# Will this change to a Trainium2 kernel pass its check?

The kernel runs 3 model parts in a row (mamba780, stable3, mt5d) on the 8 cores of one Trainium2 chip. It is written with Tile and Bass and kept as a source tree under src/, which a build step joins into one file. The check builds it, runs it in the instruction-level simulator with the race detector on, and compares the outputs with a reference. The source before the change passes.

## The change

~~~diff
--- a/src/common/stream.py
+++ b/src/common/stream.py
@@ -7,7 +7,7 @@
         self.flight = DEPTH
     def enter(self, done):
         self.counts, self.done = [0] * DEPTH, done
-    def load(self, tensor, out, source):
+    def load(self, tensor, out, source, run=None):
         slot = self.issued % DEPTH
         sem = self.ring[slot]
         if self.counts[slot]:
@@ -15,7 +15,7 @@
         before = (self.issued - self.flight) % DEPTH
         if self.flight < DEPTH and self.counts[before]:
             self.nc.sync.wait_ge(self.ring[before], self.counts[before])
-        self.nc.sync.dma_start(out=out, in_=source).then_inc(sem, 16)
+        self.nc.sync.dma_start(out=out, in_=source, **({"max_dma_last_dim": run} if run else {})).then_inc(sem, 16)
         self.issued += 1
         self.counts[slot] += 16
         self.done[(sem, self.counts[slot])] = [tensor[:]]
--- a/src/schedule.py
+++ b/src/schedule.py
@@ -32,8 +32,9 @@
         m_load.weights(g, m, ins, at, at.pid)
         s_load.cache(g, s.k, ins["stable3_k_past"], range(1))
         s_vectors = g.stream.vectors("s_vectors", nc.sync, s_load.vectors(s, ins))
-        s_load.cache(g, s.k, ins["stable3_k_past"], range(1, 12))
-        s_load.projections(g, s, ins, range(0, 3))
+        s_load.cache(g, s.k, ins["stable3_k_past"], range(1, 6))
+        s_load.cache(g, s.k, ins["stable3_k_past"], range(6, 12), (0, 384, 640))
+        s_load.projections(g, s, ins, range(5))
         switch(g, LOG_EXP)
         at.ready = consts.build(g)
         at.cleared = links.clear(g, m)
@@ -62,10 +63,6 @@
         switch(g, LOG_EXP)
     x.deal(m.every[:].bitcast(INT32), m.mine[:].bitcast(INT32), "R p S c -> S p R c")
     with g.section("turn a"):
-        s_load.head_weights(g, s, ins, at.pid)
-        s_load.rest_weights(g, s, ins, at.pid)
-        for names, tiles in ((("w_q", "w_k", "w_v"), (t.wq, t.wk, t.wv)), (("w_ck", "w_cv", "w_cq"), (t.wck, t.wcv, t.wcq))):
-            t_load.heads(g, ins, at.pid, names, tiles)
         turns.turn("ADADADADADADADAD")
     with g.section("mamba out"):
         finish.finish(g, m, at)
@@ -79,15 +76,17 @@
         own = s_load.residual(g, s, m.y0, nc.gpsimd.partition_id())
         s_norm.stats(g, s, at, m.y0)
         warm(g, 2, 14, m.y0)
-        nc.sync.wait_ge(g.dve.sem, at.arrived)
-        weights = s_load.projections(g, s, ins, range(3, 5))
         s_norm.norm(g, s, at, m.y0)
         warm(g, 2, 6)
-        project.project(g, s, at, weights)
+        project.project(g, s, at)
         v_loads = s_load.cache(g, s.v, ins["stable3_v_past"], range(8))
         nc.sync.wait_ge(*own)
         nc.sync.wait_ge(g.pe.sem, at.h_read)
         v_loads += s_load.cache(g, s.v, ins["stable3_v_past"], range(8, 12))
+        s_load.head_weights(g, s, ins, at.pid)
+        for names, tiles in ((("w_q", "w_k", "w_v"), (t.wq, t.wk, t.wv)), (("w_ck", "w_cv", "w_cq"), (t.wck, t.wcv, t.wcq))):
+            t_load.heads(g, ins, at.pid, names, tiles)
+        s_load.rest_weights(g, s, ins, at.pid)
         values.clear(g, s, at)
         project.turn(g, s, at)
         project.product(g, s, at)
@@ -159,10 +158,11 @@
         cross_attention.mix(g, t, at)
         out.add(g, s.y_rest, s.x_rest, 2, mid, done)
     x.gather(every2, t.cmix[:], "R p t -> S p R t")
-    with g.section("clock b"):
-        warm(g, 7, 13)
     with g.section("cross out"):
+        done = out.multiply(g, s, s.wo_rest, 7, tail)
         halves = add_out.add_out(g, t, at, t.every2, t.wco, t.x1, t.x2)
+        out.add(g, s.y_rest, s.x_rest, 7, tail, done)
+    x.gather(t.rests[:], s.y_rest[:], "R p c -> S p R c")
     with g.section("forward"):
         g.stream.vectors("t_own", nc.sync, [(t.x2_own, t.x2_own[:], t.x2[:, bass.ds(at.pid * 96, 96)])], t.x2)
         t_norm.norm(g, t, at, t.x2, 2)
@@ -173,15 +173,12 @@
         forward.parts(g, t, at)
     x.deal(t.every3[:], t.parts[:], "R p S c -> S p R c")
     nc.sync.dma_start(out=by_core(outs[1][:, :768]), in_=t.x[:])
-    with g.section("last"):
-        done = out.multiply(g, s, s.wo_rest, 7, tail)
-        forward.finish(g, t)
-        out.add(g, s.y_rest, s.x_rest, 7, tail, done)
-    x.gather(t.last[:], t.y[:], "R p c -> S p R c")
-    x.gather(t.rests[:], s.y_rest[:], "R p c -> S p R c")
-    nc.sync.dma_start(out=by_core(outs[2][:, :]), in_=t.last[:])
     nc.sync.dma_start(out=by_core(outs[1][:, 768:1536]), in_=t.rests[:, :, :sc.MID_OUT])
     nc.sync.dma_start(out=by_core(outs[1][:, 1536:]), in_=t.rests[:, :, sc.MID_OUT:])
+    with g.section("last"):
+        forward.finish(g, t)
+    x.gather(t.last[:], t.y[:], "R p c -> S p R c")
+    nc.sync.dma_start(out=by_core(outs[2][:, :]), in_=t.last[:])
 def run(g, m, s, t, x, ins, outs):
     at = SimpleNamespace(pb={}, st={}, diag={}, powers={}, qb={})
     m.g_o = g.vectors.add(ins["mamba780_g_o"])
--- a/src/stable3/load.py
+++ b/src/stable3/load.py
@@ -14,14 +14,16 @@
         tile, tickets[i] = p.w[i], []
         for j, name in enumerate(("w_q", "w_k", "w_v")):
             rows = ins["stable3_" + name].rearrange("(p k) c -> p k c", k=c.KT)[:, c.GROUP * i:c.GROUP * (i + 1), :]
-            tickets[i].append(g.stream.load(tile, tile[:, j], rows))
+            tickets[i].append(g.stream.load(tile, tile[:, j], rows, run=256))
     return tickets
-def cache(g, tiles, source, loads=range(2 * c.PAIRS // c.IN_TILE)):
+def cache(g, tiles, source, loads=range(2 * c.PAIRS // c.IN_TILE), cuts=(0, c.ROW)):
     tickets = []
     for first in (c.IN_LOAD * i for i in loads):
         tile, at = tiles[first // c.IN_TILE][:].rearrange("p (m x) -> p m x", x=c.ROW), first % c.IN_TILE
         rows = source[2 * first:2 * (first + c.IN_LOAD)].rearrange("(m q) h (hi lo) e -> (q h hi) m (lo e)", q=2, lo=c.LOW)
-        tickets.append(g.stream.load(tiles[first // c.IN_TILE], tile[:, at:at + c.IN_LOAD, :], rows))
+        for a, b in zip(cuts, cuts[1:]):
+            ticket = g.stream.load(tiles[first // c.IN_TILE], tile[:, at:at + c.IN_LOAD, a:b], rows[:, :, a:b])
+        tickets.append(ticket)
     return tickets
 def head_weights(g, p, ins, pid):
     rows = ins["stable3_w_o"].rearrange("(k p) c -> p k c", p=c.HEAD)
--- a/src/stable3/project.py
+++ b/src/stable3/project.py
@@ -1,14 +1,11 @@
 from concourse import mybir
 from src.stable3 import config as c
 Act, Alu, Axis = mybir.ActivationFunctionType, mybir.AluOpType, mybir.AxisListType
-def project(g, p, at, tickets):
+def project(g, p, at):
     nc, pe, act, dve = g.nc, g.pe, g.act, g.dve
     nc.tensor.wait_ge(dve.sem, at.ht_dve)
     nc.tensor.wait_ge(act.sem, at.ht_act)
     for kt in range(c.KT):
-        if kt % c.GROUP == 0:
-            for ticket in tickets.get(kt // c.GROUP, ()):
-                nc.tensor.wait_ge(*ticket)
         tile = p.w[kt // c.GROUP]
         for i in range(3):
             last = nc.tensor.matmul(g.arena.bank(2 + i)[:c.B, :c.OWN], p.ht[:, kt, :], tile[:, i, kt % c.GROUP, :],
~~~

## Review

The change moves several loads in src/schedule.py, drops the ticket waits in project and moves the rest-projection work earlier. How does a stream load order slot counts, waits and the done table in src/common/stream.py?

~~~text
$ cat -n src/common/stream.py | sed -n '1,70p'
1	DEPTH = 8
2	class Stream:
3	    def __init__(self, tc):
4	        self.tc, self.nc = tc, tc.nc
5	        self.ring = [tc.alloc_semaphore(f"load{i}") for i in range(DEPTH)]
6	        self.counts, self.issued, self.done = [0] * DEPTH, 0, None
7	        self.flight = DEPTH
8	    def enter(self, done):
9	        self.counts, self.done = [0] * DEPTH, done
10	    def load(self, tensor, out, source):
11	        slot = self.issued % DEPTH
12	        sem = self.ring[slot]
13	        if self.counts[slot]:
14	            self.nc.sync.wait_ge(sem, self.counts[slot])
15	        before = (self.issued - self.flight) % DEPTH
16	        if self.flight < DEPTH and self.counts[before]:
17	            self.nc.sync.wait_ge(self.ring[before], self.counts[before])
18	        self.nc.sync.dma_start(out=out, in_=source).then_inc(sem, 16)
19	        self.issued += 1
20	        self.counts[slot] += 16
21	        self.done[(sem, self.counts[slot])] = [tensor[:]]
22	        return sem, self.counts[slot]
23	    def vectors(self, name, engine, loads, *sources):
24	        sem, count = self.tc.alloc_semaphore(name), 16 * len(loads)
25	        for _, out, source in loads:
26	            engine.dma_start(out=out, in_=source).then_inc(sem, 16)
27	        self.done[(sem, count)] = [t[:] for t in {id(t): t for t in [*sources, *(t for t, _, _ in loads)]}.values()]
28	        return sem, count
~~~

The previous lines give load's counts. Nothing yet shows where the tiles are placed. Which files exist in src?

~~~text
$ wc -l src/*
    1 src/NAME
  206 src/build.py
   31 src/common/arena.py
   10 src/common/clock.py
   29 src/common/consts.py
   12 src/common/exchange.py
    9 src/common/memory.py
    6 src/common/norms.py
   33 src/common/section.py
   28 src/common/stream.py
    3 src/common/tables.py
   22 src/common/vectors.py
   33 src/main.py
   10 src/mamba780/config.py
   58 src/mamba780/conv.py
   36 src/mamba780/decay.py
   19 src/mamba780/finish.py
   21 src/mamba780/gate.py
   35 src/mamba780/links.py
   28 src/mamba780/load.py
   41 src/mamba780/mix.py
   37 src/mamba780/norm.py
   35 src/mamba780/plan.py
   23 src/mt5d/add_out.py
   13 src/mt5d/config.py
   59 src/mt5d/cross_attention.py
   50 src/mt5d/forward.py
   19 src/mt5d/load.py
   57 src/mt5d/norm.py
   60 src/mt5d/own_attention.py
   36 src/mt5d/plan.py
   12 src/mt5d/prepare.py
   44 src/mt5d/source.py
  192 src/schedule.py
   27 src/stable3/config.py
   29 src/stable3/keys.py
   39 src/stable3/load.py
   18 src/stable3/masks.py
   50 src/stable3/norm.py
   14 src/stable3/out.py
   42 src/stable3/plan.py
   52 src/stable3/project.py
   25 src/stable3/queries.py
   29 src/stable3/scores.py
   41 src/stable3/softmax.py
   48 src/stable3/values.py
 1722 total
~~~

Stream.load waits on its own slot at lines 13-14 and records each load in the done table at line 21. What does src/common/section.py do with done at the entry and exit of a section?

~~~text
$ cat -n src/common/section.py | sed -n '1,33p'
1	class Count:
2	    def __init__(self, tc, name):
3	        self.sem, self.n = tc.alloc_semaphore(name), 0
4	    def up(self, instruction):
5	        instruction.then_inc(self.sem, 1)
6	        self.n += 1
7	        return self.n
8	class Program:
9	    def __init__(self, tc, arena, consts, vectors, stream):
10	        self.tc, self.nc, self.arena, self.consts, self.vectors, self.stream = tc, tc.nc, arena, consts, vectors, stream
11	        self.pe, self.act, self.dve, self.pool = (Count(tc, n) for n in ("pe", "act", "dve", "pool"))
12	        self.open = None
13	    def section(self, name):
14	        return Section(self, name)
15	    def finished(self, *tensors):
16	        for count in (self.pe, self.act, self.dve, self.pool):
17	            if count.n:
18	                self.open.done.setdefault((count.sem, count.n), []).extend(t[:] for t in tensors)
19	class Section:
20	    def __init__(self, program, name):
21	        self.program, self.done = program, {}
22	        self.guard = program.tc.tile_critical(name=name, done=self.done)
23	    def __enter__(self):
24	        p = self.program
25	        for count in (p.pe, p.act, p.dve, p.pool):
26	            count.n = 0
27	        p.open = self
28	        p.stream.enter(self.done)
29	        self.guard.__enter__()
30	        return self
31	    def __exit__(self, *error):
32	        self.program.open = None
33	        return self.guard.__exit__(*error)
~~~

The placement of tiles is still open. How does src/stable3/plan.py place wo_head, wo_rest, x_rest, y_rest, the w tiles and the k and v caches?

~~~text
$ cat -n src/stable3/plan.py | sed -n '1,42p'
1	from src.common.arena import BF16, F32
2	from src.stable3 import config as c
3	class Plan:
4	    def __init__(self, r):
5	        def take(region, name, shape, dtype):
6	            tensor = region.take("s_" + name, shape, dtype)
7	            setattr(self, name, tensor)
8	        keys, values, first, second, third = (x.again() for x in (r.keys, r.values, r.first, r.second, r.third))
9	        self.k = [keys.take(f"s_k{i}", [128, c.IN_TILE * c.ROW], BF16) for i in range(c.PAIRS // c.IN_TILE)]
10	        self.v = [values.take(f"s_v{i}", [128, c.IN_TILE * c.ROW], BF16) for i in range(c.PAIRS // c.IN_TILE)]
11	        self.w = [third.take(f"s_w{i}", [128, 3, c.GROUP, c.OWN], BF16) for i in range(c.KT // c.GROUP)]
12	        take(first, "wo_head", [c.HEAD, 32, c.HEAD_OUT], BF16)
13	        take(first, "wo_rest", [c.HEAD, 32, c.REST_OUT], BF16)
14	        take(r.values.again(49920), "h", [128, c.D], BF16)
15	        take(second, "every", [c.HEAD, 32 * c.B + 32], BF16)
16	        for name, shape, dtype in (
17	            ("gb", [128, 2, c.KT], BF16), ("gain", [128, 2, c.KT], F32), ("turn", [c.B, 2, 2 * c.ROT], BF16),
18	            ("sums", [128, 3], F32), ("weights", [128, 3], F32), ("mean", [128, 1], F32), ("sq", [128, 2], F32), ("var", [128, 1], F32), ("mean2", [128, 1], F32),
19	            ("log", [128, 1], F32), ("rstd", [128, 1], F32),
20	            ("ht", [128, c.KT, c.B], BF16), ("q", [c.B, c.HEADS, 2 * c.PAD + c.HEAD], BF16), ("k_new", [c.B, c.HEADS, c.HEAD], BF16), ("straight", [c.B, 2, c.HEADS, 2 * c.ROT], F32), ("swap", [c.B, 2, c.HEADS, 2, c.ROT], F32), ("k_raw", [c.B, c.HEADS, c.HEAD], F32),
21	            ("v_new", [c.B, c.OWN], BF16), ("s_new", [c.B, c.HEADS], F32),
22	            ("new", [128, c.THIRDS], F32), ("top", [128, c.THIRDS], F32), ("shift_by", [128, c.THIRDS], F32), ("total", [128, c.THIRDS], F32),
23	            ("p_new", [128, c.THIRDS], F32), ("inverse", [128, c.THIRDS], F32),
24	            ("by_seq", [c.B, 2, 16], F32),
25	            ("third", [c.B, c.THIRDS], F32),
26	            ("by_pair", [128, 16, 2], F32),
27	            ("by_head", [128, 2, 2], F32),
28	            ("by_side", [128, 2], F32),
29	            ("x_head", [c.B, c.HEAD_OUT], BF16), ("x_rest", [c.B, c.REST_OUT], BF16),
30	        ):
31	            take(r.rest, name, shape, dtype)
32	        work = r.third.again()
33	        for name, shape, dtype in (
34	            ("product", [c.B, c.HEADS, c.HEAD], F32), ("s_spread", [c.B, 2, 2, 16, 2], F32), ("qb", [128, 12, c.HEADS, c.B], BF16),
35	            ("mask", [128, c.LOW, 2, 16], F32), ("st", [128, c.THIRDS, c.SPAN], F32), ("e", [128, c.THIRDS, c.SPAN], BF16), ("p", [128, c.THIRDS, c.SPAN], BF16),
36	            ("pb", [128, c.THIRDS, c.LOW, c.IN_THIRD, 2 * c.HEADS], BF16), ("p_spread", [128, c.THIRDS, 32], F32),
37	            ("new_diag", [c.B, c.HEADS, c.B], BF16), ("mix", [c.HEAD, c.HEADS, c.B], BF16),
38	            ("y_head", [c.B, c.HEAD_OUT], BF16), ("y_rest", [c.B, c.REST_OUT], BF16),
39	        ):
40	            take(work, name, shape, dtype)
41	        self.spare = work
42	        self.gaps = [second, first, r.rest]
~~~

The project matmul lost its ticket waits. What is in the rest of src/stable3/project.py, including the waits of turn and product and the reads of w?

~~~text
$ cat -n src/stable3/project.py | sed -n '1,52p'
1	from concourse import mybir
2	from src.stable3 import config as c
3	Act, Alu, Axis = mybir.ActivationFunctionType, mybir.AluOpType, mybir.AxisListType
4	def project(g, p, at, tickets):
5	    nc, pe, act, dve = g.nc, g.pe, g.act, g.dve
6	    nc.tensor.wait_ge(dve.sem, at.ht_dve)
7	    nc.tensor.wait_ge(act.sem, at.ht_act)
8	    for kt in range(c.KT):
9	        if kt % c.GROUP == 0:
10	            for ticket in tickets.get(kt // c.GROUP, ()):
11	                nc.tensor.wait_ge(*ticket)
12	        tile = p.w[kt // c.GROUP]
13	        for i in range(3):
14	            last = nc.tensor.matmul(g.arena.bank(2 + i)[:c.B, :c.OWN], p.ht[:, kt, :], tile[:, i, kt % c.GROUP, :],
15	                                    start=kt == 0, stop=kt == c.KT - 1)
16	    at.qkv = pe.up(last)
17	    g.finished(p.ht, *p.w, *g.arena.pairs[1:3])
18	def turn(g, p, at):
19	    nc, pe, act, dve = g.nc, g.pe, g.act, g.dve
20	    nc.scalar.wait_ge(pe.sem, at.qkv)
21	    at.k_raw = act.up(nc.scalar.copy(p.k_raw[:].rearrange("p h e -> p (h e)"), g.arena.bank(3)[:c.B, :c.OWN]))
22	    act.up(nc.scalar.copy(p.v_new[:], g.arena.bank(4)[:c.B, :c.OWN]))
23	    nc.vector.wait_ge(pe.sem, at.qkv)
24	    at.turned = rotate(g, p, nc.vector, dve, g.arena.bank(2)[:c.B, :c.OWN].rearrange("p (h e) -> p h e", h=c.HEADS), p.q[:, :, c.PAD:c.PAD + c.HEAD], 0)
25	    g.finished(p.q, p.k_raw, p.v_new, p.turn, p.straight, p.swap, *g.arena.pairs[1:3])
26	def rotate(g, p, engine, count, source, out, i):
27	    shape = [c.B, c.HEADS, 2 * c.ROT]
28	    count.up(engine.tensor_tensor(p.straight[:, i], source[:, :, :2 * c.ROT], p.turn[:, 0, :].unsqueeze(1).to_broadcast(shape), Alu.mult))
29	    for s in range(2):
30	        sin = p.turn[:, 1, c.ROT * s:c.ROT * (s + 1)].unsqueeze(1).to_broadcast([c.B, c.HEADS, c.ROT])
31	        crossed = count.up(engine.tensor_tensor(p.swap[:, i, :, s, :], source[:, :, c.ROT * (1 - s):c.ROT * (2 - s)], sin, Alu.mult))
32	    count.up(engine.tensor_copy(out[:, :, 2 * c.ROT:], source[:, :, 2 * c.ROT:]))
33	    engine.wait_ge(count.sem, crossed)
34	    return count.up(engine.tensor_tensor(out[:, :, :2 * c.ROT], p.straight[:, i], p.swap[:, i].rearrange("p h s r -> p h (s r)"), Alu.add))
35	def product(g, p, at):
36	    nc, act, dve, pool = g.nc, g.act, g.dve, g.pool
37	    nc.gpsimd.wait_ge(act.sem, at.k_raw)
38	    turned = rotate(g, p, nc.gpsimd, pool, p.k_raw[:], p.k_new[:], 1)
39	    nc.gpsimd.wait_ge(pool.sem, turned)
40	    nc.gpsimd.wait_ge(dve.sem, at.turned)
41	    at.product = pool.up(nc.gpsimd.tensor_tensor(p.product[:], p.q[:, :, c.PAD:c.PAD + c.HEAD], p.k_new[:], Alu.mult))
42	    g.finished(p.q, p.k_raw, p.k_new, p.turn, p.straight, p.swap, p.product)
43	def spread(g, p, at):
44	    nc, dve = g.nc, g.dve
45	    nc.vector.wait_ge(g.pool.sem, at.product)
46	    summed = dve.up(nc.vector.tensor_reduce(p.s_new[:], p.product[:], Axis.X, Alu.add))
47	    nc.vector.wait_ge(dve.sem, summed)
48	    shape = [c.B, 2, 16, 2]
49	    new = p.s_new[:].rearrange("p (a l) -> p a l", a=2).unsqueeze(2).to_broadcast(shape)
50	    for q in range(2):
51	        at.s_spread = dve.up(nc.vector.tensor_tensor(p.s_spread[:, q], p.by_seq[:, q].unsqueeze(1).unsqueeze(3).to_broadcast(shape), new, Alu.mult))
52	    g.finished(p.product, p.s_new, p.s_spread, p.by_seq)
~~~

The tail product moves from the section last into cross out. Which banks and waits does src/stable3/out.py use in multiply and add?

~~~text
$ cat -n src/stable3/out.py | sed -n '1,14p'
1	from concourse import mybir
2	from src.stable3 import config as c
3	Alu = mybir.AluOpType
4	def multiply(g, p, weights, bank, cols):
5	    ps = g.arena.bank(bank)[:, :cols.stop - cols.start]
6	    for i in range(32):
7	        last = g.nc.tensor.matmul(ps, p.every[:, c.B * i:c.B * i + 128], weights[:, i, cols], start=i == 0, stop=i == 31)
8	    done = g.pe.up(last)
9	    g.finished(p.every, weights, g.arena.pairs[bank // 2])
10	    return done
11	def add(g, y, x, bank, cols, done):
12	    g.nc.vector.wait_ge(g.pe.sem, done)
13	    g.dve.up(g.nc.vector.tensor_tensor(y[:, cols], g.arena.bank(bank)[:c.B, :cols.stop - cols.start], x[:, cols], Alu.add))
14	    g.finished(y, x, g.arena.pairs[bank // 2])
~~~

In cross out the tail product now sits ahead of add_out. Which banks, marks and engines does src/mt5d/add_out.py use, and do they meet the tail product?

~~~text
$ cat -n src/mt5d/add_out.py | sed -n '1,23p'
1	from src.mt5d import config as c
2	def add_out(g, p, at, every, weights, x, total, tickets=()):
3	    nc, k, pe, act, dve = g.nc, g.consts, g.pe, g.act, g.dve
4	    flat = x[:] if len(x.shape) == 2 else x[:].rearrange("p r c -> p (r c)")
5	    ready = []
6	    for half in range(2):
7	        cols = slice(c.HALF * half, c.HALF * (half + 1))
8	        nc.tensor.matmul(g.arena.bank(4 + half)[:c.T, :c.HALF], k.ident[:c.T, :c.T], flat[:, cols], start=True, stop=False)
9	    for ticket in tickets:
10	        nc.tensor.wait_ge(*ticket)
11	    for half in range(2):
12	        cols = slice(c.HALF * half, c.HALF * (half + 1))
13	        ps = g.arena.bank(4 + half)[:c.T, :c.HALF]
14	        for r in range(8):
15	            last = nc.tensor.matmul(ps, every[:, c.T * r:c.T * r + c.T], weights[:, r, cols], start=False, stop=r == 7)
16	        done = pe.up(last)
17	        if not half:
18	            at.added = done
19	        count, engine, copy = (dve, nc.vector, nc.vector.tensor_copy) if half else (act, nc.scalar, nc.scalar.copy)
20	        engine.wait_ge(pe.sem, done)
21	        ready.append((count.sem, count.up(copy(total[:, cols], ps))))
22	    g.finished(every, weights, x, total, k.ident, g.arena.pairs[2])
23	    return ready
~~~

The plan places s_w and a work list that holds mask and qb in third, both by again(). What are the spans of the regions in src/common/memory.py?

~~~text
$ cat -n src/common/memory.py | sed -n '1,9p'
1	SIZE = 211968
2	SPANS = {
3	    "keys": (0, 61440),
4	    "values": (61440, 122976),
5	    "first": (122976, 147552),
6	    "second": (147552, 156864),
7	    "third": (156864, 195264),
8	    "rest": (195264, 211968),
9	}
~~~

The spans put third (bytes 156864 to 195264) apart from values, first and second. Where is tile_critical described in docs?

~~~text
$ grep -rnE 'tile_critical|max_dma_last_dim|MAX_DMA_LAST_DIM|manual_schedule' docs
(library or docs, not printed)
~~~

Without the ticket waits in project, the order of the w loads rests on what Tile adds around a section with done. How is a done list used, by 02-tile.md?

~~~text
$ cat -n docs/trainium-docs/programming-models/02-tile.md | sed -n '116,174p'
(library or docs, not printed)
~~~

By line 153 of 02-tile.md, code after a section with done that depends on how the body used a listed tile is held until the listed value, which can cover the w loads without tickets. Where are tiles listed as finished, and how does Pool wait in values.clear?

~~~text
$ grep -rnE '\.tensors|gpsimd\.wait_ge|finished\(p\.|finished\(\*|self\.cc|def (gather|deal)' src
src/stable3/norm.py:7:    nc.gpsimd.wait_ge(*ticket)
src/stable3/norm.py:10:    g.finished(p.turn, p.gain, p.gb)
src/stable3/queries.py:6:    g.finished(p.q)
src/stable3/queries.py:25:    g.finished(p.q, p.qb, k.ident, g.arena.pairs[0], g.arena.pairs[2])
src/stable3/masks.py:18:    g.finished(p.by_seq, p.third, p.by_pair, p.by_head, p.by_side, p.weights, k.ident32)
src/stable3/values.py:6:    nc.gpsimd.wait_ge(pe.sem, at.qkv)
src/stable3/values.py:9:    g.finished(p.pb, p.every)
src/stable3/values.py:22:    g.finished(p.p_spread, p.by_pair, p.p_new, p.by_head, p.new_diag, k.ident32, g.arena.pairs[3])
src/stable3/values.py:38:    g.finished(p.pb, *p.v[2 * n:2 * n + 2], g.arena.pairs[2])
src/stable3/values.py:48:    g.finished(p.v_new, p.new_diag, p.mix, g.arena.pairs[2])
src/stable3/project.py:17:    g.finished(p.ht, *p.w, *g.arena.pairs[1:3])
src/stable3/project.py:25:    g.finished(p.q, p.k_raw, p.v_new, p.turn, p.straight, p.swap, *g.arena.pairs[1:3])
src/stable3/project.py:37:    nc.gpsimd.wait_ge(act.sem, at.k_raw)
src/stable3/project.py:39:    nc.gpsimd.wait_ge(pool.sem, turned)
src/stable3/project.py:40:    nc.gpsimd.wait_ge(dve.sem, at.turned)
src/stable3/project.py:42:    g.finished(p.q, p.k_raw, p.k_new, p.turn, p.straight, p.swap, p.product)
src/stable3/project.py:52:    g.finished(p.product, p.s_new, p.s_spread, p.by_seq)
src/stable3/scores.py:20:    g.finished(p.qb, *p.k[2 * n:2 * n + 2], banks)
src/stable3/scores.py:29:    g.finished(p.st, banks)
src/stable3/softmax.py:12:    g.finished(p.s_spread, p.third, p.new, p.by_side, p.mask, g.arena.pairs[3])
src/stable3/softmax.py:25:    g.finished(p.top, p.st, p.mask, p.shift_by, p.e, p.total, p.p_new, p.new)
src/stable3/softmax.py:41:    g.finished(p.e, p.total, p.p_new, p.inverse, p.p, p.pb)
src/stable3/out.py:9:    g.finished(p.every, weights, g.arena.pairs[bank // 2])
src/mamba780/mix.py:21:    g.finished(p.skip_diag, p.ut, p.vd, p.link, p.mg, p.m, p.m2, p.sg, p.sgo, g.arena.pairs[2])
src/mamba780/mix.py:41:    g.finished(p.w_o, p.mg, p.m2, p.mine, k.ones, *g.arena.pairs[:3])
src/mamba780/norm.py:37:    g.finished(p.x, p.xt, p.g_a, p.junk, p.ssq, p.log, p.rstd, p.rdiag, p.rb, k.ident, k.ident32, k.ones32, k.eps5, *g.arena.pairs[:2])
src/mamba780/decay.py:27:    g.finished(p.xt, p.w_dt, p.z, p.z_abs, p.z_exp, p.z_log, p.dt, p.ea, p.adt, p.adt_up, p.rstd, p.dt_bias, p.a_log, k.upto32, g.arena.pairs[1])
src/mamba780/decay.py:36:    g.finished(p.adt_up, p.fade, k.after32, g.arena.pairs[0])
src/mamba780/links.py:9:    g.finished(p.wide, p.vd)
src/mamba780/links.py:21:    g.finished(p.ut, p.gm, p.fade, p.link, k.upto32, g.arena.pairs[1])
src/mamba780/links.py:35:    g.finished(p.ut, p.vd, p.dt, k.ident, g.arena.pairs[1])
src/mamba780/gate.py:21:    g.finished(p.w_z, p.xt, p.gate, p.gate_tanh, p.sg, p.sgo, g.vectors.columns, p.rb, g.arena.pairs[1])
src/mamba780/plan.py:5:        self.tensors = []
src/mamba780/plan.py:8:            tensor = region.take("m_" + name, shape, dtype, self.tensors)
src/mamba780/conv.py:24:    g.finished(p.taps, p.taps_t, p.tap_diag, k.ident, g.arena.pairs[bank // 2])
src/mamba780/conv.py:31:    g.finished(p.skip, p.skip_diag, k.ident)
src/mamba780/conv.py:57:    g.finished(p.ut, p.tanh, p.wide, p.tap_diag, p.rb, p.xt, weights, g.arena.pairs[banks[0] // 2], g.arena.pairs[banks[1] // 2])
src/mamba780/finish.py:19:    g.finished(p.every, p.sq, p.sq_log, p.r2, p.y, p.x_own, k.ident, k.eps5, g.arena.pairs[0])
src/common/consts.py:6:        self.tensors = []
src/common/consts.py:8:            return region.take(name, shape, dtype, self.tensors)
(66 lines in all)
~~~

values.py line 6 shows Pool waiting for at.qkv. Does gather reserve the inbox in src/common/exchange.py?

~~~text
$ cat -n src/common/exchange.py | sed -n '1,12p'
1	ALL = [list(range(8))]
2	class Exchange:
3	    def __init__(self, collective):
4	        self.cc, self.sems = collective, iter(collective.sems)
5	    def gather(self, every, mine, pattern):
6	        sem = next(self.sems)
7	        count = self.cc.remote_dma_broadcast_einops(every, mine, remote_sem=sem, repeat=pattern)
8	        self.cc.wait_inc(sem, count, acquire=[every])
9	    def deal(self, every, mine, pattern):
10	        sem = next(self.sems)
11	        count = self.cc.remote_dma_broadcast_einops(every, mine, remote_sem=sem, rearrange=pattern)
12	        self.cc.wait_inc(sem, count, acquire=[every])
~~~

The last lines show that each gather or deal takes the next semaphore in call order and acquires its inbox; they show no reservation of the inbox, and what guards it stays unread. The question for this verdict is whether the changed kernel builds, orders its accesses and matches the reference.

## Verdict

1. The change loads all five s_w groups in mamba in, drops the arrived wait and tickets, cuts k loads, moves head loads into attention and the tail product into cross out.
2. Bytes of s_w: third spans 156864 to 195264 (memory.py), apart from values, first and second. In third, pb's clear waits for at.qkv (values.py 6), and product waits through k_raw. This point is closed.
3. Lost tickets: stream.py 21 lists each load in done; by 02-tile.md 153 Tile holds later code that depends on how a body used a listed tile until that tile's value. This point is closed. Cut k loads are each listed too.
4. Moved head loads: SP reaches them after h_read; slot waits meet only earlier loads of that slot.
5. Bank 7: add_out uses banks 4 and 5; multiply and add list pair 3. This point is closed.
6. The earlier rests gather takes the next semaphore in call order. Its remote write weighs most; the reservation was unread, so it stays open, but every2's gather precedes it. Likely safe: passes.

Forecast: passes.

## The check

~~~text
tile_stack_mamba780_stable3_mt5d.py: 43 modules, 1550 lines
Relative error of output 0 in the simulator: 3.768e-03
Relative error of output 1 in the simulator: 4.823e-03
Relative error of output 2 in the simulator: 7.770e-03
1 passed
~~~

## What the pass rests on

The check passed with relative errors up to 7.770e-03. The dropped tickets leave the done entries of the w loads as the guard of project's matmuls. Does the race detector follow orders of semaphores or only overlap in time, since those loads are queued in an earlier section than project?

~~~text
$ grep -rnE '[Rr]ace detect|RaceCondition|happens-before|vector clock' docs
(library or docs, not printed)
~~~

The changed projections function issues the s_w loads that stream.py lists in done. What are the exact lines of projections in src/stable3/load.py as they now stand?

~~~text
$ cat -n src/stable3/load.py | sed -n '11,28p'
11	def projections(g, p, ins, groups):
12	    tickets = {}
13	    for i in groups:
14	        tile, tickets[i] = p.w[i], []
15	        for j, name in enumerate(("w_q", "w_k", "w_v")):
16	            rows = ins["stable3_" + name].rearrange("(p k) c -> p k c", k=c.KT)[:, c.GROUP * i:c.GROUP * (i + 1), :]
17	            tickets[i].append(g.stream.load(tile, tile[:, j], rows, run=256))
18	    return tickets
19	def cache(g, tiles, source, loads=range(2 * c.PAIRS // c.IN_TILE), cuts=(0, c.ROW)):
20	    tickets = []
21	    for first in (c.IN_LOAD * i for i in loads):
22	        tile, at = tiles[first // c.IN_TILE][:].rearrange("p (m x) -> p m x", x=c.ROW), first % c.IN_TILE
23	        rows = source[2 * first:2 * (first + c.IN_LOAD)].rearrange("(m q) h (hi lo) e -> (q h hi) m (lo e)", q=2, lo=c.LOW)
24	        for a, b in zip(cuts, cuts[1:]):
25	            ticket = g.stream.load(tiles[first // c.IN_TILE], tile[:, at:at + c.IN_LOAD, a:b], rows[:, :, a:b])
26	        tickets.append(ticket)
27	    return tickets
28	def head_weights(g, p, ins, pid):
~~~

Whether the detector follows semaphores or time alone is left open here. Each load of s_w enters done through stream.py, as the lines of projections show. This run is to find out whether those entries alone order project's matmuls behind the w_k and w_v loads.

With the tickets gone, the done entries of the 15 s_w loads are what makes Tile hold PE in attention until the weights have arrived. The patch keeps each semaphore and count but lists a tile under its w_q load only, so the w_k and w_v loads are declared with no tile. PE should then read tile[:, 1] and tile[:, 2] of s_w4 with no wait on their loads, and the detector should report DMA write against matmul read.

~~~diff
--- a/src/stable3/load.py
+++ b/src/stable3/load.py
@@ -15,6 +15,8 @@
         for j, name in enumerate(("w_q", "w_k", "w_v")):
             rows = ins["stable3_" + name].rearrange("(p k) c -> p k c", k=c.KT)[:, c.GROUP * i:c.GROUP * (i + 1), :]
             tickets[i].append(g.stream.load(tile, tile[:, j], rows, run=256))
+            if j:
+                g.stream.done[tickets[i][-1]] = []
     return tickets
 def cache(g, tiles, source, loads=range(2 * c.PAIRS // c.IN_TILE), cuts=(0, c.ROW)):
     tickets = []
~~~

The kernel should build and the run should stop with a data race (RaceCondition) between a load of w_k or w_v into an s_w tile and a matmul of project on PE in attention.

~~~text
tile_stack_mamba780_stable3_mt5d.py: 43 modules, 1552 lines
E   concourse.bass_interp.WorkerRaceCondition: Worker process crashed during simulation: 1 (exit code 1), 2 (exit code 1), 3 (exit code 1), 4 (exit code 1), 5 (exit code 1), 6 (exit code 1), 7 (exit code 1), 8 (exit code 1)
E   Worker 1 raised bass_rust.RaceCondition: Single-core race (core 0)
E   READ(timed_kernel/s_w0_167) without proper synchronization with prior op WRITE(timed_kernel/s_w0_167) that updates load6 to 48, but this READ only waited on load6 >= 32. The prior op is SDMA packets on HWDGE queue of SP (qSPDynamicHW) engines 0,1,2,3,4,5,6,7,8,9,10,11,12,13,14,15 (#32 on engine 0).
E   Prior Instruction I-342 :  SP DMACopy wait:S[load6]>=32 out=[dt.bfloat16@timed_kernel/s_w0_167_set+1280:[[3840, 128], [128, 10], [1, 128]]] in=[dt.bfloat16@stable3_w_k_set:[[6400, 128], [128, 10], [1, 128]]] queue=qSPDynamicHW mode=Copy oob_is_err=True cce_op=AluOpType.bypass single_packet=False ant_dge_precooked=True  update:S[load6]+=16 layer=timed_kernel
E   Current Instruction I-1293 :  PE Matmult out=[dt.float32@pair1_set+512:[[1024, 96], [1, 320]]] in=[dt.bfloat16@timed_kernel/s_w0_167_set+1280:[[3840, 128], [1, 320]], dt.bfloat16@timed_kernel/s_ht_187_set:[[1920, 128], [1, 96]]] start_tensor_calc=True stop_tensor_calc=False tile_size=(128, 128) tile_position=(0, 0)  layer=timed_kernel
E   Prior WRITE AP: PhysicalAccessPattern(ap=[[3840, 128], [128, 10], [1, 128]], offset=1280, dtype=dt.bfloat16, dynamic_ap_info=None, memref='timed_kernel/s_w0_167', memsetref='timed_kernel/s_w0_167_set', shape_register=None, bass_ap=None)
E   Current READ AP: PhysicalAccessPattern(ap=[[3840, 128], [1, 320]], offset=1280, dtype=dt.bfloat16, dynamic_ap_info=None, memref='timed_kernel/s_w0_167', memsetref='timed_kernel/s_w0_167_set', shape_register=None, bass_ap=None)
E   Shadow view of prior WRITE:604
E   Shadow view of current READ:919
E   Prior Instruction Traceback:
E     File "test_sim_stack_mamba780_stable3_mt5d.py", line 1161, in test_tile_stack_mamba780_stable3_mt5d
E       _rtest()
E     File "test_sim_stack_mamba780_stable3_mt5d.py", line 867, in test_tile_stack_mamba780_stable3_mt5d
E       _ret = tile_stack_mamba780_stable3_mt5d_kernel(tc, ins, outs)
E     File "src/main.py:33, in tile_stack_mamba780_stable3_mt5d_kernel
E       schedule__run(g, m, s, t, common_exchange__Exchange(cc), ins, outs)
E     File "src/schedule.py:187, in schedule__run
E       schedule__mamba(g, m, s, t, at, x, ins, outs, turns)
E     File "src/schedule.py:37, in schedule__mamba
E       stable3_load__projections(g, s, ins, range(5))
E     File "src/stable3/load.py:17, in stable3_load__projections
E       tickets[i].append(g.stream.load(tile, tile[:, j], rows, run=256))
E     File "src/common/stream.py:18, in load
E       self.nc.sync.dma_start(out=out, in_=source, **({"max_dma_last_dim": run} if run else {})).then_inc(sem, 16)
E   Current Instruction Traceback:
E     File "test_sim_stack_mamba780_stable3_mt5d.py", line 1161, in test_tile_stack_mamba780_stable3_mt5d
E       _rtest()
E     File "test_sim_stack_mamba780_stable3_mt5d.py", line 867, in test_tile_stack_mamba780_stable3_mt5d
E       _ret = tile_stack_mamba780_stable3_mt5d_kernel(tc, ins, outs)
E     File "src/main.py:33, in tile_stack_mamba780_stable3_mt5d_kernel
E       schedule__run(g, m, s, t, common_exchange__Exchange(cc), ins, outs)
E     File "src/schedule.py:188, in schedule__run
E       src = schedule__stable(g, m, s, t, at, x, ins, outs, turns)
E     File "src/schedule.py:81, in schedule__stable
E       stable3_project__project(g, s, at)
E     File "src/stable3/project.py:11, in stable3_project__project
E       last = nc.tensor.matmul(g.arena.bank(2 + i)[:stable3_config__B, :stable3_config__OWN], p.ht[:, kt, :], tile[:, i, kt % stable3_config__GROUP, :],
E   caused by RuntimeError: in instruction I-1293: OpDebugInfo(OpDebugInfoData { op_name: None, tensorizer_id: None, filename: Some("tile_stack_mamba780_stable3_mt5d.py"), lineno: Some(1005), bass_funcname: Some("stable3_project__project"), kernel_name: Some("test_tile_stack_mamba780_stable3_mt5d:timed_kernel"), 
E   (The other workers' errors are in this exception's `raised`, and on stderr.)
1 failed
~~~

## Why

All s_w loads are now queued on SP in mamba in, and project's PE matmuls read them in attention without tickets; their order rests on src/common/stream.py listing each load's tile in done under its semaphore and count. With the w_k and w_v lists emptied, the run stopped with a RaceCondition: a matmul read s_w0 at offset 1280 having waited on load6 only for 32, while the w_k load's write brings load6 to 48. Project awaited no ticket for s_w0 before the change either; the runs isolate neither s_w3 and s_w4 nor the cut k loads, moved head loads and earlier rests gather.

In these runs, s_w loads read in a later section without tickets passed with each load's tile listed in done, and raced once the w_k and w_v lists were emptied.

Read before the verdict: src/common/stream.py:1-70, src/common/section.py:1-33, src/stable3/plan.py:1-42, src/stable3/project.py:1-52, src/stable3/out.py:1-14, src/mt5d/add_out.py:1-23, src/common/memory.py:1-9, docs/trainium-docs/programming-models/02-tile.md:116-174, src/common/exchange.py:1-12.
